# Will this change to a Trainium2 kernel pass its check?

The kernel runs 3 model parts in a row (ditl, santa, persimmon) on the 8 cores of one Trainium2 chip. It is written with Tile and Bass and kept as a source tree under src/, which a build step joins into one file. The check builds it, runs it in the instruction-level simulator with the race detector on, and compares the outputs with a reference. The source before the change passes.

## The change

~~~diff
--- a/src/ditl/layer.py
+++ b/src/ditl/layer.py
@@ -69,6 +69,7 @@
     load_next(env)
     ffn.up(env, m)
     weights.down(env, range(2, 8))
+    santa_weights.up(env, (0, 1, 2))
     ffn.down(env, m)
 def finish(env, cc, slot):
     m = env.ditl
--- a/src/persimmon/keys.py
+++ b/src/persimmon/keys.py
@@ -1,24 +1,19 @@
 from src.common.groups import Groups
-from src.common.section import section
 from src.common.types import BF16
-def unit(env, s, groups, n):
+def units(env, s, ns, banks):
     nc, c = env.nc, env.consts
-    pair = env.stream.get(f"c_k{n // 4}")[:, 2 * (n % 4) : 2 * (n % 4) + 2, :]
-    def matmuls(bank):
-        for i in range(8):
-            last = nc.tensor.transpose(bank.bitcast(BF16)[:, i * 128 : (i + 1) * 128], pair[:, i // 4, (i % 4) * 128 : (i % 4 + 1) * 128], c.ident[:])
-        return last
-    eng, up, copy = ((nc.vector, s.dve, nc.vector.tensor_copy), (nc.scalar, s.act, nc.scalar.copy))[n % 2 and n < 11]
-    groups.run(matmuls, (eng, up, lambda bank: [copy(pair.rearrange("p g f -> p (g f)"), bank.bitcast(BF16))]))
-def free(env, s, ns, banks):
-    kr = [env.stream.get(f"c_k{n // 4}") for n in ns]
-    s.free(s.pe, env.consts.ident, *kr)
-    for up in (s.dve, s.act):
-        s.free(up, *kr, *env.arena.banks(*banks))
-def turn(env, m, ns, which, banks):
-    with section(env, "c_keys", which) as s:
-        groups = Groups(env, s, banks)
-        for n in ns:
-            unit(env, s, groups, n)
-        free(env, s, ns[::4], banks)
+    groups = Groups(env, s, banks)
+    for n in ns:
+        kr = env.stream.get(f"c_k{n // 4}")
+        pair = kr[:, 2 * (n % 4) : 2 * (n % 4) + 2, :]
+        def matmuls(bank):
+            for i in range(8):
+                last = nc.tensor.transpose(bank.bitcast(BF16)[:, i * 128 : (i + 1) * 128], pair[:, i // 4, (i % 4) * 128 : (i % 4 + 1) * 128], c.ident[:])
+            return last
+        eng, up, copy = ((nc.vector, s.dve, nc.vector.tensor_copy), (nc.scalar, s.act, nc.scalar.copy))[n % 2 and n < 11]
+        bank = env.arena.psum[groups.banks[groups.at % len(banks)]]
+        groups.run(matmuls, (eng, up, lambda bank: [copy(pair.rearrange("p g f -> p (g f)"), bank.bitcast(BF16))]))
+        s.free(up, kr, bank)
+        s.free(s.pe, kr)
+    s.free(s.pe, c.ident)
 
--- a/src/persimmon/layer.py
+++ b/src/persimmon/layer.py
@@ -1,5 +1,4 @@
 from src.common import consts, exchange
-from src.common.groups import Groups
 from src.persimmon import keys, ln, out, plan, prepare, proj, scores, softmax, values, weights
 from src.persimmon import rotate as turns
 def load(env):
@@ -8,16 +7,9 @@
 def coefficients(env):
     prepare.coefficients(env, env.persimmon)
     consts.ready_pool(env)
-def turn_keys(env, ns, which, banks=(6, 7, 4, 5)):
-    keys.turn(env, env.persimmon, ns, which, banks)
-def turn_first_keys(env):
-    groups = []
-    def step(s, n):
-        groups or groups.append(Groups(env, s, (4, 5)))
-        keys.unit(env, s, groups[0], n)
-        if n == 3:
-            keys.free(env, s, [n], (4, 5))
-    return step
+def turn_keys(env):
+    units = iter(range(12))
+    return lambda s, n, banks: keys.units(env, s, [next(units) for _ in range(n)], banks)
 def load_projection(env, i):
     weights.projection(env, i)
 def load_values(env, js):
--- a/src/persimmon/weights.py
+++ b/src/persimmon/weights.py
@@ -1,14 +1,14 @@
 def keys(env, js):
     w = env.ins["persimmon_k_past"].rearrange("b h s d -> (b h s d)").rearrange("(g p f) -> p g f", p=128, f=512)
     for j in js:
-        env.stream.load(f"c_k{j}", [128, 8, 512], lambda t, j=j: [(t[:], w[:, 8 * j : 8 * j + 8, :])], slot=12 + j)
+        env.stream.load(f"c_k{j}", [128, 8, 512], lambda t, j=j: [(t[:], w[:, 8 * j : 8 * j + 8, :])], slot=(6, 12, 7)[j])
 def values(env, js):
     w = env.ins["persimmon_v_past"].rearrange("b h s d -> (b h s d)").rearrange("(g p f) -> p g f", p=128, f=512)
     for j in js:
-        env.stream.load(f"c_v{j}", [128, 8, 512], lambda t, j=j: [(t[:], w[:, 8 * j : 8 * j + 8, :])], slot=(8, 0, 1)[j])
+        env.stream.load(f"c_v{j}", [128, 8, 512], lambda t, j=j: [(t[:], w[:, 8 * j : 8 * j + 8, :])], slot=(8, 4, 5)[j])
 def projection(env, i):
     n = "qkv"[i]
     env.stream.load(f"c_w{n}", [128, 16, 256], lambda t: [(t[:], env.ins[f"persimmon_w_{n}"].rearrange("(p k) c -> p k c", k=16))], slot=9 + i)
 def out(env):
-    env.stream.load("c_o", [128, 16, 256], lambda t: [(t[:], env.ins["persimmon_w_o"].rearrange("(k p) c -> p k c", p=128))], slot=10)
+    env.stream.load("c_o", [128, 16, 256], lambda t: [(t[:], env.ins["persimmon_w_o"].rearrange("(k p) c -> p k c", p=128))], slot=13)
 
--- a/src/santa/layer.py
+++ b/src/santa/layer.py
@@ -14,7 +14,6 @@
     env.pack_b.turn(nc, env.arena.bank(3), env.consts.ident)
     fold.bias(env, m)
     weights.out(env)
-    persimmon_weights.keys(env, (1, 2))
 def give(cc, slot, m, g, t):
     exchange.scatter(cc, slot, getattr(m, f"zo{g}{t}")[:], getattr(m, f"po{g}{t}")[:], "R (S i) f -> S (R i) f", i=16)
 def attention_half(env):
@@ -34,14 +33,15 @@
         out.load(env, m)
         persimmon.load(env)
         env.stream.behind(m.xt1)
-        weights.up(env, range(4))
-        persimmon.turn_keys(env, range(4, 12), 0)
+        weights.up(env, (3,))
+        warm.up(env, 20, 3)
         qkv.first(env, m)
         products = out.Products(env, m)
         attention.early(env, m, products)
         for t in range(3):
             give(cc, 3 + t, m, 0, t)
         qkv.later(env, m)
+        warm.up(env, 6, 3, 2)
         sums(env, 0, 0, (6, 7))
         attention.late(env, m, products, second(env, 0))
         share(env, cc, 9, 0)
@@ -79,25 +79,24 @@
         share(env, cc, 0, 1)
         stream.sent(m.h21a, m.h21b)
         persimmon.coefficients(env)
-        persimmon_weights.keys(env, (0,))
+        persimmon_weights.keys(env, range(3))
+        for i in range(3):
+            persimmon.load_projection(env, i)
         ffn.up(env, m, 0, 3, b_up)
         stream.pause()
+        persimmon.load_values(env, (0,))
         ditl.finish(env, cc, 2)
+        keys = persimmon.turn_keys(env)
         for part in range(4):
-            ffn.up(env, m, 1, part, b_up)
+            ffn.up(env, m, 1, part, b_up, (lambda s: keys(s, 2, (6, 7))) if part else None)
             stream.pause()
-            if part < 3:
-                persimmon.load_projection(env, part)
-            else:
-                persimmon.load_values(env, (0,))
-            if part in (1, 2):
-                out.add_bias(env, m, part - 1, 6, 2)
-        down(env, cc, 3, 1, 2, 0, persimmon.turn_first_keys(env))
+            (lambda: persimmon.load_values(env, (1,)), lambda: persimmon.load_values(env, (2,)), lambda: persimmon.load_output(env), lambda: None)[part]()
+            if part in (0, 1):
+                out.add_bias(env, m, part, 2, 2)
+        down(env, cc, 3, 1, 2, 0, lambda s, n: keys(s, 1, (4, 5)))
         ditl.store(env, 0, 1)
-        persimmon.load_values(env, (1,))
-        down(env, cc, 4, 1, 0, 1, lambda s, n: ffn.add_up(env, m, s, 1, 2, 4, per.work) if n == 2 else None)
+        down(env, cc, 4, 1, 0, 1, lambda s, n: (lambda: keys(s, 1, (2, 3)), lambda: keys(s, 1, (2, 3)), lambda: ffn.add_up(env, m, s, 1, 2, 4, per.work), lambda: None)[n]())
         ditl.store(env, 2, 3)
-        persimmon.load_values(env, (2,))
         down(env, cc, 5, 1, 1, 0, persimmon.norm(env), [lambda: persimmon.share(env, cc, 6)])
         ditl.store(env, 4, 5, 6, 7)
         ffn.sums(env, m, 1, 0, 2, 4)
@@ -127,7 +126,6 @@
         persimmon.rotate(env)
         exchange.switch(env, persimmon.share_rows(env, cc, 0), *(to_core_0(env, cc, 1 + t, 1, t) for t in (2, 0, 1)))
         store(env, 5, 3, 4)
-        persimmon.load_output(env)
         down(env, cc, 5, 0, 1, 0, persimmon.score(env))
         persimmon.base(env)
         persimmon.maxima(env)
--- a/src/santa/plan.py
+++ b/src/santa/plan.py
@@ -1,7 +1,7 @@
 from src.common.types import BF16, F32, KB
 A = 4 * KB
 T = A + 196 * KB
-SLOTS = [A + (100 + 8 * i) * KB for i in range(12)]
+SLOTS = [A + (100 + 8 * i if i < 12 else 8 * i - 20) * KB for i in range(15)]
 ROWS = lambda at: ([128, 2048], BF16, at)
 TABLE = {
     "wf": ([128, 8, 512], BF16, A + 44 * KB),
@@ -33,7 +33,7 @@
     "mix1": ([128, 2, 384], BF16, A + 2 * KB),
     "pairs32": ([128, 128], F32, A + 27 * KB),
     "pairs16": ([128, 128], BF16, A + 27 * KB + 512),
-    "po00": ROWS(SLOTS[5]), "po01": ROWS(SLOTS[5] + 4 * KB), "po02": ROWS(SLOTS[6]),
+    "po00": ROWS(SLOTS[12]), "po01": ROWS(SLOTS[12] + 4 * KB), "po02": ROWS(SLOTS[6]),
     "po10": ROWS(SLOTS[6] + 4 * KB), "po11": ROWS(SLOTS[9]), "po12": ROWS(SLOTS[9] + 4 * KB),
     "zo00": ROWS(SLOTS[10]), "zo01": ROWS(SLOTS[10] + 4 * KB), "zo02": ROWS(SLOTS[11]),
     "zo10": ROWS(SLOTS[11] + 4 * KB), "zo11": ROWS(SLOTS[8]), "zo12": ROWS(SLOTS[8] + 4 * KB),
@@ -52,6 +52,6 @@
     **{f"part0{t}": ROWS(A + (52 + 4 * t) * KB) for t in range(3)},
     **{f"z{t}": ROWS(A + (64 + 4 * t) * KB) for t in range(3)},
     **{f"y1{t}": ([128, 1024], BF16, A + (10, 24, 0)[t] * KB) for t in range(3)},
-    **{f"y0{t}": ([128, 1024], BF16, SLOTS[3] + 2 * t * KB) for t in range(3)},
+    **{f"y0{t}": ([128, 1024], BF16, SLOTS[14] + 2 * t * KB) for t in range(3)},
 }
 
--- a/src/santa/weights.py
+++ b/src/santa/weights.py
@@ -7,8 +7,8 @@
     env.stream.load("b_o", [128, 2, 2048], lambda t: [(t[:], tiled(env.ins["santa_w_o"], 0, 2))], slot=7)
 def up(env, js):
     for j in js:
-        env.stream.load(f"b_up{j}", [128, 16, 256], lambda t, j=j: [(t[:], tiled(env.ins["santa_w_up"], 0, 16, (256 * j, 256 * j + 256)))], slot=j)
+        env.stream.load(f"b_up{j}", [128, 16, 256], lambda t, j=j: [(t[:], tiled(env.ins["santa_w_up"], 0, 16, (256 * j, 256 * j + 256)))], slot=(4, 5, 13, 14)[j])
 def down(env, js):
     for j in js:
-        env.stream.load(f"b_down{j}", [128, 2, 2048], lambda t, j=j: [(t[:], tiled(env.ins["santa_w_down"], 2 * j, 2))], slot=4 + j)
+        env.stream.load(f"b_down{j}", [128, 2, 2048], lambda t, j=j: [(t[:], tiled(env.ins["santa_w_down"], 2 * j, 2))], slot=j)
 
~~~

## Review

The diff moves the slots of b_up, b_down, c_k, c_v and c_o, adds entries 12 to 14, at a lower address, to SLOTS in src/santa/plan.py, and runs persimmon key turns inside santa sections. Which lines of src/ place tiles through SLOTS, load a stream slot, or construct Groups, so that sharers of the moved bytes can be listed?

~~~text
$ grep -rnE 'SLOTS|slot=|Groups\(|class Groups|stream\.(behind|pause|sent)|groups\.at' src
src/ditl/layer.py:47:        env.stream.behind(m.xt0, m.xt1)
src/ditl/layer.py:65:    env.stream.behind(m.mix0, m.mix1)
src/ditl/weights.py:4:    env.stream.load(f"a_mod{part}", [128, cols.stop - cols.start], lambda t: [(t[:], env.ins["ditl_w_mod"][:, cols])], slot=(0, 6)[part])
src/ditl/weights.py:7:        env.stream.load(f"a_{name}{j}", [128, 4, 1024], lambda t, j=j: [(t[:], tiled(env.ins[f"ditl_w_{name}"], 4 * j, 4))], slot=slots[j])
src/ditl/weights.py:9:    env.stream.load("a_qkv", [128, 3, 8, 128], lambda t: [(t[:, i], env.ins[f"ditl_w_{n}"].rearrange("(p k) c -> p k c", k=8)) for i, n in enumerate("qkv")], slot=2)
src/ditl/weights.py:15:        env.stream.load(f"a_up{j}", [128, 8, 512], lambda t, part=part: [(t[:], tiled(env.ins["ditl_w_up"], 0, 8, part))], slot=(10, 11, 0, 1, 2, 3, 4, 5)[j])
src/common/groups.py:1:class Groups:
src/common/stream.py:3:SLOTS = 12
src/common/stream.py:9:        self.sems = [env.tc.alloc_semaphore(f"slot{i}") for i in range(SLOTS + 3)]
src/common/stream.py:30:        at = RING + slot * SLOT if slot < SLOTS else CACHE + (slot - SLOTS) * SLOT
src/santa/layer.py:36:        env.stream.behind(m.xt1)
src/santa/layer.py:50:        env.stream.sent(m.po10, m.po11, m.po12)
src/santa/layer.py:80:        stream.sent(m.h21a, m.h21b)
src/santa/layer.py:84:        stream.pause()
src/santa/layer.py:88:            stream.pause()
src/santa/layer.py:111:    env.stream.sent(part)
src/santa/layer.py:144:        stream.pause()
src/santa/plan.py:4:SLOTS = [A + (100 + 8 * i) * KB for i in range(12)]
src/santa/plan.py:36:    "po00": ROWS(SLOTS[5]), "po01": ROWS(SLOTS[5] + 4 * KB), "po02": ROWS(SLOTS[6]),
src/santa/plan.py:37:    "po10": ROWS(SLOTS[6] + 4 * KB), "po11": ROWS(SLOTS[9]), "po12": ROWS(SLOTS[9] + 4 * KB),
src/santa/plan.py:38:    "zo00": ROWS(SLOTS[10]), "zo01": ROWS(SLOTS[10] + 4 * KB), "zo02": ROWS(SLOTS[11]),
src/santa/plan.py:39:    "zo10": ROWS(SLOTS[11] + 4 * KB), "zo11": ROWS(SLOTS[8]), "zo12": ROWS(SLOTS[8] + 4 * KB),
src/santa/plan.py:55:    **{f"y0{t}": ([128, 1024], BF16, SLOTS[3] + 2 * t * KB) for t in range(3)},
src/santa/weights.py:4:    load("b_kv", [128, 2, 2, 8, 128], lambda t: [(t[:, i], ins[n].rearrange("(h p k) c -> p h k c", **shape)) for i, n in enumerate(("santa_w_k", "santa_w_v"))], slot=8)
src/santa/weights.py:5:    load("b_q", [128, 2, 8, 256], lambda t: [(t[:], ins["santa_w_q"].rearrange("(h p k) c -> p h k c", **shape))], slot=9)
src/santa/weights.py:7:    env.stream.load("b_o", [128, 2, 2048], lambda t: [(t[:], tiled(env.ins["santa_w_o"], 0, 2))], slot=7)
src/santa/weights.py:10:        env.stream.load(f"b_up{j}", [128, 16, 256], lambda t, j=j: [(t[:], tiled(env.ins["santa_w_up"], 0, 16, (256 * j, 256 * j + 256)))], slot=j)
src/santa/weights.py:13:        env.stream.load(f"b_down{j}", [128, 2, 2048], lambda t, j=j: [(t[:], tiled(env.ins["santa_w_down"], 2 * j, 2))], slot=4 + j)
src/santa/ffn.py:35:        groups = Groups(env, s, (4, 5))
src/santa/ffn.py:54:        groups = Groups(env, s, (6, 7))
src/persimmon/layer.py:16:        groups or groups.append(Groups(env, s, (4, 5)))
src/persimmon/plan.py:2:from src.santa.plan import SLOTS
src/persimmon/plan.py:22:    "ys": ([48, 8, 256], BF16, SLOTS[9]),
src/persimmon/weights.py:4:        env.stream.load(f"c_k{j}", [128, 8, 512], lambda t, j=j: [(t[:], w[:, 8 * j : 8 * j + 8, :])], slot=12 + j)
src/persimmon/weights.py:8:        env.stream.load(f"c_v{j}", [128, 8, 512], lambda t, j=j: [(t[:], w[:, 8 * j : 8 * j + 8, :])], slot=(8, 0, 1)[j])
src/persimmon/weights.py:11:    env.stream.load(f"c_w{n}", [128, 16, 256], lambda t: [(t[:], env.ins[f"persimmon_w_{n}"].rearrange("(p k) c -> p k c", k=16))], slot=9 + i)
src/persimmon/weights.py:13:    env.stream.load("c_o", [128, 16, 256], lambda t: [(t[:], env.ins["persimmon_w_o"].rearrange("(k p) c -> p k c", p=128))], slot=10)
src/persimmon/keys.py:20:        groups = Groups(env, s, banks)
~~~

The grep listed the placements, loads and four Groups constructions; ffn.py:54 uses banks (6, 7), which the diff also passes to keys.units inside ffn.up. The hazards named so far are shared slot bytes, queue order of loads, and two Groups on one pair of banks. How does Groups.run choose a bank and wait for its earlier readers, and where does its count begin?

~~~text
$ cat -n src/common/groups.py | sed -n '1,40p'
1	class Groups:
2	    def __init__(self, env, s, banks):
3	        self.env, self.s, self.banks, self.at = env, s, banks, 0
4	        self.freed = {b: None for b in banks}
5	    def run(self, matmuls, *outs):
6	        b = self.banks[self.at % len(self.banks)]
7	        self.at += 1
8	        for count, n in self.freed[b] or ():
9	            self.env.nc.tensor.wait_ge(count.sem, n)
10	        bank = self.env.arena.bank(b)
11	        n = self.s.pe.up(matmuls(bank))
12	        self.freed[b] = []
13	        for engine, count, f in outs:
14	            engine.wait_ge(self.s.pe.sem, n)
15	            for inst in f(bank):
16	                count.up(inst)
17	            self.freed[b].append((count, count.n))
18	        return bank
~~~

The same grep pointed to src/santa/ffn.py:35 and 54 as the Groups that share a section with keys.units in the diff. Where do ffn.up and ffn.down call the extra callback of the diff, which banks are in use then, and which frees follow the callback?

~~~text
$ cat -n src/santa/ffn.py | sed -n '1,75p'
1	from src.common.groups import Groups
2	from src.common.section import section
3	from src.common.types import ACT, ADD
4	from src.santa import config as cfg
5	FIRST, SECOND = [*range(0, 5), *range(8, 13)], [*range(5, 8), *range(13, 16)]
6	def moving(m, g, k):
7	    a, b = tokens(m, g)
8	    return a[:, :, FIRST.index(k), :] if k in FIRST else b[:, :, SECOND.index(k), :]
9	def tokens(m, g):
10	    return ((m.h2s0a, m.h2s0b), (m.h2s1a, m.h2s1b))[g]
11	def weights(env, n, k):
12	    return env.stream.get(f"b_up{n // 2}")[:, k, n % 2 * 128 : n % 2 * 128 + 128]
13	def up_first(env, m, bias):
14	    nc, a = env.nc, env.arena
15	    with section(env, "b_up0", 0) as s:
16	        for ks in (FIRST, SECOND):
17	            for n in range(4):
18	                for k in ks:
19	                    last = nc.tensor.matmul(a.bank(4 + n)[:, 0:384], weights(env, n, k), moving(m, 0, k), start=k == FIRST[0], stop=k == SECOND[-1])
20	                if ks is SECOND:
21	                    nc.scalar.wait_ge(s.pe.sem, s.pe.up(last))
22	                    s.act.up(gelu(env, m, s, 0, n, a.bank(4 + n), bias))
23	                    s.free(s.act, *a.banks(4 + n))
24	                    if n % 2:
25	                        s.free(s.act, getattr(m, f"hid0{n // 2}"))
26	        env.stream.go(nc.tensor)
27	        s.free(s.pe, *tokens(m, 0), *(env.stream.get(f"b_up{j}") for j in range(2)))
28	        s.free(s.act, m.cols)
29	def gelu(env, m, s, g, n, bank, bias):
30	    out = getattr(m, f"hid{g}{n // 2}")[:, n % 2, :].rearrange("p (t s i) -> p s t i", t=3, s=8)
31	    return env.nc.scalar.activation(out, bank[:, 0:384].rearrange("p (s t i) -> p s t i", s=8, t=3), ACT.Gelu_apprx_tanh, bias=m.cols[:, bias + n : bias + n + 1])
32	def up(env, m, g, part, bias, between=None):
33	    nc, a = env.nc, env.arena
34	    with section(env, f"b_up{g}{part}", part % 2) as s:
35	        groups = Groups(env, s, (4, 5))
36	        for n in (2 * part, 2 * part + 1):
37	            def matmuls(bank):
38	                for k in range(cfg.KT):
39	                    last = nc.tensor.matmul(bank[:, 0:384], weights(env, n, k), moving(m, g, k), start=k == 0, stop=k == cfg.KT - 1)
40	                return last
41	            groups.run(matmuls, (nc.scalar, s.act, lambda bank: [gelu(env, m, s, g, n, bank, bias)]))
42	            s.free(s.act, a.psum[4 + n % 2])
43	            if between and n % 2 == 0:
44	                between(s)
45	        if g == 0 and part == 3:
46	            nc.scalar.preload_act_table(ACT.Exp)
47	        env.stream.go(nc.tensor)
48	        s.free(s.pe, *tokens(m, g), env.stream.get(f"b_up{part}"))
49	        s.free(s.act, getattr(m, f"hid{g}{part}"), m.cols)
50	def down(env, m, g, t, which, between=None):
51	    nc, a, hids, part = env.nc, env.arena, [getattr(m, f"hid{g}{i}") for i in range(4)], getattr(m, f"part{g}{t}")
52	    ws = [env.stream.get(f"b_down{j}") for j in range(4)]
53	    with section(env, f"b_down{g}{t}", which) as s:
54	        groups = Groups(env, s, (6, 7))
55	        for nb in range(4):
56	            cols = slice(nb * 512, (nb + 1) * 512)
57	            def matmuls(bank):
58	                for k in range(cfg.HID):
59	                    last = nc.tensor.matmul(bank, hids[k // 2][:, k % 2, t * 128 : (t + 1) * 128], ws[k // 2][:, k % 2, cols], start=k == 0, stop=k == cfg.HID - 1)
60	                return last
61	            groups.run(matmuls, (nc.scalar, s.act, lambda bank: [nc.scalar.copy(part[:, cols], bank)]))
62	            s.free(s.act, a.psum[6 + nb % 2])
63	            out = s.act.n
64	            if between:
65	                between(s, nb)
66	        env.stream.go(nc.tensor)
67	        s.free(s.pe, *hids, *ws)
68	        s.free(s.act, part, at=out)
69	    return part
70	def add_up(env, m, s, g, t, b, stats=None, go=False):
71	    nc, a, z, y, x1 = env.nc, env.arena, getattr(m, f"z{t}"), getattr(m, f"y{g}{t}"), (m.x10, m.x11)[g]
72	    for pair in range(2):
73	        ps, cols = a.bank(b + pair), slice(512 * pair, 512 * pair + 512)
74	        for h in range(2):
75	            at = 512 * (pair + 2 * h)
~~~

groups.py:3-4 starts each Groups at 0 with None as the freed entry of each bank, so four keys.units calls of one unit on banks (4, 5) all take bank 4 without a wait from Groups; ffn.py:62 names one bank per column block in s.free, 6 or 7, and lines 64-65 then call the callback. Hazards: unguarded bank 4 reuse, slot overlap, load queue order. Where are arena.bank, psum, section and free defined?

~~~text
$ grep -rnE 'def (bank|banks|free|section|up|load|get|go|behind|sent|pause|flush|take|release)\b|class |psum' src/common
src/common/warm.py:11:def up(env, n, bank, which=0):
src/common/bias.py:1:def load(eng, rows, vectors):
src/common/section.py:3:class Count:
src/common/section.py:6:    def up(self, inst, by=1):
src/common/section.py:10:class Section:
src/common/section.py:15:    def free(self, count, *tensors, at=None):
src/common/section.py:18:def section(env, name, which=0):
src/common/arena.py:4:class Arena:
src/common/arena.py:10:        pairs = [nc.alloc_psum_tensor(f"pair{i}", [P, 2, BANK], F32) for i in range(2)]
src/common/arena.py:11:        self.psum = [pairs[0], pairs[0], pairs[1], pairs[1], *(nc.alloc_psum_tensor(f"bank{i}", [P, 1, BANK], F32) for i in range(4, 8))]
src/common/arena.py:23:    def bank(self, i, n=1):
src/common/arena.py:24:        return self.psum[i][:, :, :] if n == 2 else self.psum[i][:, i % 2 if i < 4 else 0, :]
src/common/arena.py:25:    def banks(self, *which):
src/common/arena.py:26:        return list({id(self.psum[i]): self.psum[i] for i in which}.values())
src/common/arena.py:27:class Table:
src/common/groups.py:1:class Groups:
src/common/stream.py:6:class Stream:
src/common/stream.py:12:    def behind(self, *sources):
src/common/stream.py:17:    def sent(self, *sources):
src/common/stream.py:20:    def pause(self):
src/common/stream.py:27:    def go(self, engine):
src/common/stream.py:29:    def load(self, name, shape, srcs, slot):
src/common/stream.py:39:    def get(self, name):
src/common/columns.py:2:class Pack:
src/common/columns.py:5:    def load(self, eng, name, vector):
src/common/env.py:3:class Env:
src/common/exchange.py:5:class Due:
~~~

arena.py:11-24 shows that bank returns a plain view and adds no wait, and that banks 0-1 and 2-3 each are one tensor. Bank 4 reuse then depends on what a section does at entry and at each free. How do Count.up and Section.free record releases in src/common/section.py, and do they wait on anything in mid-section?

~~~text
$ cat -n src/common/section.py | sed -n '1,50p'
1	from contextlib import contextmanager
2	ENGINES = ("pe", "act", "dve", "pool", "sp")
3	class Count:
4	    def __init__(self, sem):
5	        self.sem, self.n = sem, 0
6	    def up(self, inst, by=1):
7	        inst.then_inc(self.sem, by)
8	        self.n += by
9	        return self.n
10	class Section:
11	    def __init__(self, sems, done):
12	        self.done = done
13	        for name, sem in zip(ENGINES, sems):
14	            setattr(self, name, Count(sem))
15	    def free(self, count, *tensors, at=None):
16	        self.done.setdefault((count.sem, count.n if at is None else at), []).extend(t[:] for t in tensors)
17	@contextmanager
18	def section(env, name, which=0):
19	    done = {}
20	    s = Section(env.sems[which], done)
21	    with env.tc.tile_critical(name=name, done=done):
22	        yield s
23	        for e in ENGINES:
24	            c = getattr(s, e)
25	            if c.n:
26	                done.setdefault((c.sem, c.n), [])
~~~

The class listing of the same grep also placed the slot loads in src/common/stream.py:6-39. The open hazard there is byte overlap and load order after b_up, b_down, c_k, c_v and c_o move. Where do RING and CACHE lie, and which queue issues each load?

~~~text
$ cat -n src/common/stream.py | sed -n '1,50p'
1	from src.common.types import BF16, KB
2	SLOT = 8 * KB
3	SLOTS = 12
4	RING = 104 * KB
5	CACHE = 80 * KB
6	class Stream:
7	    def __init__(self, env):
8	        self.env, self.loads = env, {}
9	        self.sems = [env.tc.alloc_semaphore(f"slot{i}") for i in range(SLOTS + 3)]
10	        self.gate, self.held = env.tc.alloc_semaphore("gate"), 0
11	        self.paused = env.tc.alloc_semaphore("paused")
12	    def behind(self, *sources):
13	        sp = self.env.nc.sync
14	        with self.env.tc.tile_critical(name="behind", done={(self.paused, 1): [t[:] for t in sources]}):
15	            sp.clobber_nop([sp.lower_ap(t[:]) for t in sources])
16	            sp.nop().then_inc(self.paused, 1)
17	    def sent(self, *sources):
18	        self.held += 1
19	        self.behind(*sources)
20	    def pause(self):
21	        self.held += 1
22	        with self.env.tc.tile_critical(name="pause", done={(self.paused, 1): []}):
23	            self.env.nc.sync.wait_ge(self.gate, self.held)
24	            self.env.nc.sync.nop().then_inc(self.paused, 1)
25	    def close(self):
26	        self.behind(*{t.name: t for t in self.loads.values()}.values())
27	    def go(self, engine):
28	        engine.nop().then_inc(self.gate, 1)
29	    def load(self, name, shape, srcs, slot):
30	        at = RING + slot * SLOT if slot < SLOTS else CACHE + (slot - SLOTS) * SLOT
31	        t = self.env.arena.place(f"w_{name}", shape, BF16, at)
32	        parts, done, sem = srcs(t), {}, self.sems[slot]
33	        with self.env.tc.tile_critical(name=f"load_{name}", done=done):
34	            for view, src in parts:
35	                self.env.nc.sync.dma_start(out=view, in_=src).then_inc(sem, 16)
36	            done[(sem, 16 * len(parts))] = [t[:]]
37	        self.loads[name] = t
38	        return t
39	    def get(self, name):
40	        return self.loads[name]
~~~

The diff changes load order and callbacks in src/santa/layer.py, and the first grep put pause and sent at lines 50, 80, 84, 88, 111 and 144. Which calls surround the down calls whose callbacks run one keys unit at a time on banks (4, 5) and (2, 3)?

~~~text
$ cat -n src/santa/layer.py | sed -n '60,122p'
60	    m = env.santa
61	    for i, part in enumerate("ab"):
62	        src = getattr(m, f"h2{g}{part}")
63	        exchange.gather(cc, slot + i, getattr(m, f"h2s{g}{part}")[:], src[:], "R p k i -> S p R k i")
64	        if i == 0:
65	            exchange.settle(env, src)
66	def up_half(env):
67	    tc, m, c, stream, per = env.tc, env.santa, env.consts, env.stream, env.persimmon
68	    b_up, one = env.pack_b.at["b_up"][0], second(env, 1)
69	    ffn.up_first(env, m, b_up)
70	    sums(env, 1, 2, (1, 3))
71	    landing = [t[:] for t in ffn.tokens(m, 1)] + [env.y0_all[:, :, :], m.z0[:], m.z1[:], m.z2[:], per.hs[:]]
72	    def level(s):
73	        one.spread(s)
74	        one.level(s)
75	    ffn.up(env, m, 0, 2, b_up, level)
76	    with tc.collective(replica_groups=ALL, shared_outs=landing, sems=7) as cc:
77	        with section(env, "b_ln2", 1) as s:
78	            one.turn(s)
79	        share(env, cc, 0, 1)
80	        stream.sent(m.h21a, m.h21b)
81	        persimmon.coefficients(env)
82	        persimmon_weights.keys(env, (0,))
83	        ffn.up(env, m, 0, 3, b_up)
84	        stream.pause()
85	        ditl.finish(env, cc, 2)
86	        for part in range(4):
87	            ffn.up(env, m, 1, part, b_up)
88	            stream.pause()
89	            if part < 3:
90	                persimmon.load_projection(env, part)
91	            else:
92	                persimmon.load_values(env, (0,))
93	            if part in (1, 2):
94	                out.add_bias(env, m, part - 1, 6, 2)
95	        down(env, cc, 3, 1, 2, 0, persimmon.turn_first_keys(env))
96	        ditl.store(env, 0, 1)
97	        persimmon.load_values(env, (1,))
98	        down(env, cc, 4, 1, 0, 1, lambda s, n: ffn.add_up(env, m, s, 1, 2, 4, per.work) if n == 2 else None)
99	        ditl.store(env, 2, 3)
100	        persimmon.load_values(env, (2,))
101	        down(env, cc, 5, 1, 1, 0, persimmon.norm(env), [lambda: persimmon.share(env, cc, 6)])
102	        ditl.store(env, 4, 5, 6, 7)
103	        ffn.sums(env, m, 1, 0, 2, 4)
104	        ffn.sums(env, m, 1, 1, 2, 2)
105	def down(env, cc, slot, g, t, which, between=None, ahead=()):
106	    m = env.santa
107	    part = ffn.down(env, m, g, t, which, between)
108	    for f in ahead:
109	        f()
110	    exchange.scatter(cc, slot, getattr(m, f"z{t}")[:], part[:], "R (S i) f -> S (R i) f", i=16)
111	    env.stream.sent(part)
112	def to_core_0(env, cc, slot, g, t):
113	    y, rows = getattr(env.santa, f"y{g}{t}"), (slice(16 * t + 64 * h, 16 * t + 64 * h + 16) for h in range(2))
114	    whole = env.y1[3 * g + t]
115	    return exchange.to_core_0(cc, slot, [([whole[h, r] for r in range(8)], y[at, :]) for h, at in enumerate(rows)], [whole[:, :, :, :]])
116	def store(env, *tiles):
117	    for tile in tiles:
118	        with exchange.on_core_0(env):
119	            rows = env.outs[1][128 * tile : 128 * tile + 128, :]
120	            for h in range(2):
121	                env.nc.sync.dma_start(out=rows[:, 1024 * h : 1024 * h + 1024].rearrange("(r i) f -> r i f", i=16), in_=env.y1[tile][h])
122	def down_half(env):
~~~

Section.free only appends to done, so section.py:15-16 adds no wait inside a section; stream.py:5 and 30 put slots 12 to 14 at 80 to 104 KB, and in the diff down(3) calls keys after every column block and down(4) after the first two. Both mechanisms need library rules: what does docs/ say about PSUM or SBUF accesses inside tile_critical, releases through done, and the race detector?

~~~text
$ grep -rnE 'def tile_critical|tile_critical\(|race.?detect|[Rr]ace detector|happens.before|vector clock' docs
(library or docs, not printed)
~~~

stream.py:5 and 30 with A = 4 KB in src/santa/plan.py:2 make slot 12 start at A plus 76 KB. The overlap hazard turns on the other tenants of A plus 76 to A plus 100 KB and of slots 0 to 7. Which santa tiles does the plan place there beside po00, y0 and the streamed weights?

~~~text
$ cat -n src/santa/plan.py | sed -n '1,58p'
1	from src.common.types import BF16, F32, KB
2	A = 4 * KB
3	T = A + 196 * KB
4	SLOTS = [A + (100 + 8 * i) * KB for i in range(12)]
5	ROWS = lambda at: ([128, 2048], BF16, at)
6	TABLE = {
7	    "wf": ([128, 8, 512], BF16, A + 44 * KB),
8	    "ga": ([128, 2, 2, 8], BF16, A + 58 * KB + 512),
9	    "ga32": ([128, 2, 2, 8], F32, A + 58 * KB + 576),
10	    "fold": ([128, 2, 256], F32, A + 59 * KB),
11	    "rows": ([44, 128], BF16, A + 43 * KB),
12	    "cols": ([128, 44], F32, T + 6688),
13	    "bias": ([128, 4], F32, T + 6880),
14	    "work": ([128, 64], F32, A + 8 * KB),
15	    "brow": ([128, 1024], BF16, A),
16	    "xn": ([128, 1024], BF16, A + 6 * KB),
17	    **{f"xt{g}": ([128, 8, 48], BF16, A + 40 * KB + 768 * g) for g in range(2)},
18	    "xs0": ([128, 8, 8, 48], BF16, A + 12 * KB),
19	    "xs1": ([128, 8, 8, 48], BF16, A + 18 * KB),
20	    "kv": ([128, 2, 96], BF16, A + 42 * KB),
21	    "kvs": ([128, 8, 2, 96], BF16, A + 64 * KB),
22	    "q": ([128, 2, 768], BF16, A + 28 * KB),
23	    "kt": ([128, 768], BF16, A + 31 * KB),
24	    "vt": ([128, 768], BF16, A + 32 * KB + 512),
25	    "v": ([128, 6, 128], BF16, A + 34 * KB),
26	    "p": ([128, 3, 768], BF16, A + 35 * KB + 512),
27	    "pt": ([128, 2, 768], BF16, A + 24 * KB),
28	    "mixq": ([128, 2, 128], BF16, A + 5 * KB),
29	    "nm": ([128, 12], F32, A + 5 * KB + 512),
30	    "sums": ([128, 12], F32, A + 5 * KB + 576),
31	    "rec": ([128, 12], F32, A + 5 * KB + 640),
32	    "mix0": ([128, 2, 384], BF16, A + 3 * KB + 512),
33	    "mix1": ([128, 2, 384], BF16, A + 2 * KB),
34	    "pairs32": ([128, 128], F32, A + 27 * KB),
35	    "pairs16": ([128, 128], BF16, A + 27 * KB + 512),
36	    "po00": ROWS(SLOTS[5]), "po01": ROWS(SLOTS[5] + 4 * KB), "po02": ROWS(SLOTS[6]),
37	    "po10": ROWS(SLOTS[6] + 4 * KB), "po11": ROWS(SLOTS[9]), "po12": ROWS(SLOTS[9] + 4 * KB),
38	    "zo00": ROWS(SLOTS[10]), "zo01": ROWS(SLOTS[10] + 4 * KB), "zo02": ROWS(SLOTS[11]),
39	    "zo10": ROWS(SLOTS[11] + 4 * KB), "zo11": ROWS(SLOTS[8]), "zo12": ROWS(SLOTS[8] + 4 * KB),
40	    "x10": ([128, 1024], F32, A + 12 * KB),
41	    "x11": ([128, 1024], F32, A + 16 * KB),
42	    "xn20": ([128, 1024], BF16, A + 20 * KB),
43	    "xn21": ([128, 1024], BF16, A + 22 * KB),
44	    **{f"h2{g}a": ([128, 10, 48], BF16, A + (6, 24)[g] * KB) for g in range(2)},
45	    **{f"h2{g}b": ([128, 6, 48], BF16, A + (6, 24)[g] * KB + 960) for g in range(2)},
46	    "h2s1a": ([128, 8, 10, 48], BF16, A + 40 * KB),
47	    "h2s1b": ([128, 8, 6, 48], BF16, A + 47 * KB + 512),
48	    "h2s0a": ([128, 8, 10, 48], BF16, A + 52 * KB),
49	    "h2s0b": ([128, 8, 6, 48], BF16, A + 59 * KB + 512),
50	    **{f"hid{g}{i}": ([128, 2, 384], BF16, A + (28 + 6 * g) * KB + 1536 * i) for g in range(2) for i in range(4)},
51	    **{f"part1{t}": ROWS(A + (40 + 4 * t) * KB) for t in range(3)},
52	    **{f"part0{t}": ROWS(A + (52 + 4 * t) * KB) for t in range(3)},
53	    **{f"z{t}": ROWS(A + (64 + 4 * t) * KB) for t in range(3)},
54	    **{f"y1{t}": ([128, 1024], BF16, A + (10, 24, 0)[t] * KB) for t in range(3)},
55	    **{f"y0{t}": ([128, 1024], BF16, SLOTS[3] + 2 * t * KB) for t in range(3)},
56	}
~~~

The diff loads b_up0 to b_up2 ahead in src/ditl/layer.py after weights.down(env, range(2, 8)), into slots 4, 5 and 13. The order hazard is that SP could block there on a tenant released only by later SP work. Which ditl loads and sections stand around that point?

~~~text
$ cat -n src/ditl/layer.py | sed -n '36,95p'
36	        exchange.gather(cc, 2, m.xs1[:], m.xt1[:], "R p k i -> S p R k i")
37	        consts.build_rest(env)
38	        qkv.prepare(env, m)
39	        qkv.fold(env, m, 1)
40	        pack.turn(nc, env.arena.bank(7), c.ident)
41	        pack.out(nc, m.bmod[:], "b_mod", "b_up")
42	        consts.build_sums(env)
43	        warm.up(env, 6, 5)
44	        qkv.first(env, m)
45	        attention.early(env, m)
46	        qkv.second(env, m)
47	        env.stream.behind(m.xt0, m.xt1)
48	        weights.mod(env, 1)
49	        weights.out(env)
50	        weights.up(env, range(0, 6))
51	        attention.run(env, m)
52	        exchange.gather(cc, 3, m.z1[:], m.part1[:], "R i f -> S R (i f)")
53	        for g, mix in enumerate((m.mix0, m.mix1)):
54	            exchange.scatter(cc, 4, m.mixes[:, :, g, :], mix[:], "R p (S i) -> S p R i", wait=g == 1, acquire=m.mixes[:])
55	        mod.gate(env, m, 0, 0)
56	        mod.columns(env, m, 1)
57	        warm.up(env, 13, 7, 0)
58	def feed_forward_half(env, load_next):
59	    m = env.ditl
60	    out.run(env, m)
61	    mod.gate(env, m, 1, 0)
62	    warm.up(env, 3, 7, 0)
63	    out.norm_second(env, m)
64	    warm.up(env, 4, 7)
65	    env.stream.behind(m.mix0, m.mix1)
66	    weights.up(env, (6, 7))
67	    weights.down(env, (0, 1))
68	    santa_weights.projections(env)
69	    load_next(env)
70	    ffn.up(env, m)
71	    weights.down(env, range(2, 8))
72	    ffn.down(env, m)
73	def finish(env, cc, slot):
74	    m = env.ditl
75	    exchange.switch(env, exchange.to_core_0(cc, slot, [([env.y0_all[r] for r in range(8)], m.y[:])], [env.y0_all[:, :, :]]))
76	def store(env, *tiles):
77	    for tile in tiles:
78	        p = tokens.partition(tile)
79	        with exchange.on_core_0(env):
80	            rows = env.outs[0][128 * tile : 128 * tile + 128, :].rearrange("(r i) f -> r i f", i=16)
81	            env.nc.sync.dma_start(out=rows, in_=env.y0_all[:, p : p + 16, :])
~~~

The docs grep pointed to docs/trainium-docs/programming-models/02-tile.md:118-140 and to memories/02-psum.md:206: Tile puts no waits between a critical body's own instructions, and the simulator's race detector reports accesses of two engines to one PSUM bank and quadrant that nothing orders, also where their bytes differ. How does Tile treat tensors named in done more than once or reused in the same section, and would it refuse that?

~~~text
$ cat -n docs/trainium-docs/programming-models/02-tile.md | sed -n '114,180p'
(library or docs, not printed)
~~~

02-tile.md:118-172 showed that Tile puts no waits between a critical body's own instructions, and that with done= a tile listed at more than one semaphore value counts as done once all of these values are reached. Which tiles of the ditl and persimmon plans lie on the moved slots or at 80 to 104 KB?

~~~text
$ grep -rnE '^ +("[a-z0-9_]+"|\*\*\{f).*(\b[6-9][0-9]\b|\b1[0-9][0-9]\b)[^"]*KB|"[a-z0-9_]+":.*SLOTS\[|^[A-Z]+ = .*KB' src
src/ditl/plan.py:2:A = 4 * KB
src/ditl/plan.py:5:    "x1": ([128, 1024], F32, A + 2 * KB),
src/ditl/plan.py:6:    "xn": ([128, 1024], BF16, A + 6 * KB),
src/ditl/plan.py:7:    "work": ([128, 64], F32, A + 8 * KB),
src/ditl/plan.py:8:    "own": ([128, 32], F32, A + 8 * KB + 256),
src/ditl/plan.py:9:    "cond": ([1, 128], BF16, A + 40 * KB),
src/ditl/plan.py:10:    "th": ([1, 128], F32, A + 41 * KB),
src/ditl/plan.py:11:    "srow": ([1, 128], BF16, A + 42 * KB),
src/ditl/plan.py:12:    "sc": ([128, 1], BF16, A + 8 * KB + 448),
src/ditl/plan.py:13:    "cols": ([128, 48], F32, A + 8 * KB + 480),
src/ditl/plan.py:14:    "bmod": ([128, 80], F32, A + 8 * KB + 672),
src/ditl/plan.py:15:    "rows": ([80, 128], BF16, A + 9 * KB + 32),
src/ditl/plan.py:16:    "part0": ([16, 128], BF16, A + 9 * KB + 288),
src/ditl/plan.py:17:    "part1": ([32, 128], BF16, A + 9 * KB + 544),
src/ditl/plan.py:18:    "y": ([128, 1024], BF16, A + 10 * KB),
src/ditl/plan.py:19:    "pt": ([128, 2, 8, 512], BF16, A + 12 * KB),
src/ditl/plan.py:20:    "xs0": ([128, 8, 8, 64], BF16, A + 12 * KB),
src/ditl/plan.py:21:    "xs1": ([128, 8, 8, 64], BF16, A + 20 * KB),
src/ditl/plan.py:22:    **{f"hid{i}": ([128, 8, 128], BF16, A + (28 + 2 * i) * KB) for i in range(4)},
src/ditl/plan.py:23:    "wf": ([128, 3, 8, 128], BF16, A + 28 * KB),
src/ditl/plan.py:24:    **{f"xt{g}": ([128, 8, 64], BF16, A + (34 + g) * KB) for g in range(2)},
src/ditl/plan.py:25:    "sh": ([128, 8], BF16, A + 36 * KB),
src/ditl/plan.py:26:    "bm1": ([128, 2, 8], BF16, A + 36 * KB + 32),
src/ditl/plan.py:27:    "qkb": ([128, 2], F32, A + 36 * KB + 64),
src/ditl/plan.py:28:    "b3": ([1, 3, 128], BF16, A + 36 * KB + 128),
src/ditl/plan.py:29:    "vrow": ([1, 128], BF16, A + 36 * KB + 896),
src/ditl/plan.py:30:    "brow": ([128, 1024], BF16, A + 76 * KB),
src/ditl/plan.py:31:    "q": ([128, 2, 2, 8, 64], BF16, A + 44 * KB),
src/ditl/plan.py:32:    "k": ([128, 2, 2, 8, 64], BF16, A + 48 * KB),
src/ditl/plan.py:33:    "v": ([128, 8, 2, 65], BF16, A + 52 * KB),
src/ditl/plan.py:34:    "mw": ([128, 4, 128], BF16, A + 54 * KB + 256),
src/ditl/plan.py:35:    "mixq": ([128, 8, 128], BF16, A + 55 * KB + 256),
src/ditl/plan.py:36:    "rec": ([128, 4, 4], F32, A + 57 * KB + 256),
src/ditl/plan.py:37:    "mx": ([128, 2, 4], F32, A + 57 * KB + 320),
src/ditl/plan.py:38:    "mix0": ([128, 512], BF16, A + 58 * KB),
src/ditl/plan.py:39:    "mix1": ([128, 512], BF16, A + 59 * KB),
src/ditl/plan.py:40:    "mixes": ([128, 8, 2, 64], BF16, A + 60 * KB),
src/ditl/plan.py:41:    "h2": ([128, 8, 128], BF16, A + 62 * KB),
src/ditl/plan.py:42:    "gate0": ([128, 1024], F32, A + 68 * KB),
src/ditl/plan.py:43:    "gate1": ([128, 1024], F32, A + 72 * KB),
(120 lines in all)
~~~

The listing showed the ditl plan rows: brow at A plus 76 KB is in slot 12, and b_up2 goes to slot 13, which starts at A plus 84 KB. It was cut at 40 of 120 lines, so persimmon tiles on moved slots stay open. Bank 4 reuse is decided by the lines read. Does the check report unordered accesses to that bank?

## Verdict

1. The change replaces Groups objects kept across units by a new one per keys.units call, and runs units inside santa ffn sections.
2. Before, turn_first_keys kept one Groups on banks (4, 5), so groups.py:8-9 made PE wait for a bank's earlier copy.
3. Now the units of parts 1 to 3 (two each, 0 to 5) take banks 6 and 7 once per section. down(3) calls keys(s, 1, (4, 5)) at each of four column blocks (ffn.py:55-65). Each new Groups has at = 0 and freed None (groups.py:3-4), so units 6, 7, 8 and 9 all transpose into bank 4 unguarded.
4. Unit 6 is copied on DVE, unit 7 on ACT. In block 1, ffn's own group takes bank 7 for the first time and waits for nothing. No PE wait orders unit 7's transposes behind unit 6's DVE read. At block 2 PE waits for block 0's ACT copy, not for unit 7's. Units 10 and 11 likewise both take bank 2 in down(4).
5. s.free only fills done (section.py:15-16). Tile adds no waits between the body's own instructions, and arena.bank is a plain view, so the build likely accepts it.
6. Slots: santa's tiles below slot 12 end at A + 76 KB, po, zo and y0 lie in SLOTS, and cols and bias lie above A + 196 KB; ditl brow is in slot 12, b_up2 in slot 13. Persimmon's plan and SP blocking are not fully closed and stay open, weighed lower.
7. Heaviest risk: the bank 4 overwrite, a data race.

Forecast: data race.

## The check

~~~text
tile_stack_ditl_santa_persimmon.py: 50 modules, 2054 lines
E   concourse.bass_interp.WorkerRaceCondition: Worker process crashed during simulation: 1 (exit code 1), 2 (exit code 1), 3 (exit code 1), 4 (exit code 1), 5 (exit code 1), 6 (exit code 1), 7 (exit code 1), 8 (exit code 1)
E   Worker 1 raised bass_rust.PsumBankConflict: PSUM bank conflict (core 0): PE WRITE(bank4) and the earlier DVE READ(bank4) both use PSUM bank 4, partitions 0-31, and nothing orders them: the earlier instruction is DVE instruction #260 and engine PE is only synchronized with DVE instructions through #259. Two engines may not access one 2048-byte PSUM bank within the same 32-partition quadrant at the same time, reads included and whether or not their bytes overlap (here partitions 0-127 on DVE and 0-127 on PE): the bank is one single-ported RAM per partition and the hardware does not arbitrate. On trn2 the NEFF runs to completion and NRT reports TRAINIUM_NC_ERROR_TYPE_PSUM_COLLISION (NRT_EXEC_COMPLETED_WITH_ERR, code 1004), a colliding read can return corrupted data and a colliding Activation or DVE write is mostly dropped; measured for every pairing of a PE write, an Activation read or write and a DVE read or write in one block, clean across quadrants and across banks. Order the two with a semaphore wait, or put them on different banks. (neuron-cc's scheduler fences such pairs, in a
E   Prior Instruction I-3794 : DVE TensorCopy wait:S[pe0]>=82 out=[dt.bfloat16@timed_kernel/w_c_k1_3249_set+2048:[[4096, 128], [1, 1024]]] in=[dt.bfloat16@bank4_set:[[1024, 128], [1, 1024]]]  update:S[dve0]++1 layer=timed_kernel
E   Current Instruction I-3805 :  PE Matmult out=[dt.bfloat16@bank4_set:[[1024, 128], [1, 128]]] in=[dt.bfloat16@timed_kernel/const_ident_192_set:[[128, 128], [1, 128]], dt.bfloat16@timed_kernel/w_c_k1_3249_set+3072:[[4096, 128], [1, 128]]] start_tensor_calc=True stop_tensor_calc=True is_transpose=True tile_size=(128, 128) tile_position=(0, 0)  layer=timed_kernel
E   Prior READ AP: PhysicalAccessPattern(ap=[[1024, 128], [1, 1024]], offset=0, dtype=dt.bfloat16, dynamic_ap_info=None, memref='bank4', memsetref='bank4_set', shape_register=None, bass_ap=None)
E   Current WRITE AP: PhysicalAccessPattern(ap=[[1024, 128], [1, 128]], offset=0, dtype=dt.bfloat16, dynamic_ap_info=None, memref='bank4', memsetref='bank4_set', shape_register=None, bass_ap=None)
E   Prior Instruction Traceback:
E     File "test_sim_stack_ditl_santa_persimmon.py", line 1161, in test_tile_stack_ditl_santa_persimmon
E       _rtest()
E     File "test_sim_stack_ditl_santa_persimmon.py", line 867, in test_tile_stack_ditl_santa_persimmon
E       _ret = tile_stack_ditl_santa_persimmon_kernel(tc, ins, outs)
E     File "src/main.py:24, in tile_stack_ditl_santa_persimmon_kernel
E       schedule__run(env)
E     File "src/schedule.py:8, in schedule__run
E       santa_layer__up_half(env)
E     File "src/santa/layer.py:96, in santa_layer__up_half
E       santa_layer__down(env, cc, 3, 1, 2, 0, lambda s, n: keys(s, 1, (4, 5)))
E     File "src/santa/layer.py:106, in santa_layer__down
E       part = santa_ffn__down(env, m, g, t, which, between)
E     File "src/santa/ffn.py:65, in santa_ffn__down
E       between(s, nb)
E     File "src/santa/layer.py:96, in <lambda>
E       santa_layer__down(env, cc, 3, 1, 2, 0, lambda s, n: keys(s, 1, (4, 5)))
E     File "src/persimmon/layer.py:12, in <lambda>
E       return lambda s, n, banks: persimmon_keys__units(env, s, [next(units) for _ in range(n)], banks)
E     File "src/persimmon/keys.py:15, in persimmon_keys__units
E       groups.run(matmuls, (eng, up, lambda bank: [copy(pair.rearrange("p g f -> p (g f)"), bank.bitcast(common_types__BF16))]))
E     File "src/common/groups.py:15, in run
E       for inst in f(bank):
E     File "src/persimmon/keys.py:15, in <lambda>
E       groups.run(matmuls, (eng, up, lambda bank: [copy(pair.rearrange("p g f -> p (g f)"), bank.bitcast(common_types__BF16))]))
E   Current Instruction Traceback:
E     File "test_sim_stack_ditl_santa_persimmon.py", line 1161, in test_tile_stack_ditl_santa_persimmon
E       _rtest()
E     File "test_sim_stack_ditl_santa_persimmon.py", line 867, in test_tile_stack_ditl_santa_persimmon
E       _ret = tile_stack_ditl_santa_persimmon_kernel(tc, ins, outs)
E     File "src/main.py:24, in tile_stack_ditl_santa_persimmon_kernel
E       schedule__run(env)
E     File "src/schedule.py:8, in schedule__run
E       santa_layer__up_half(env)
...
E       n = self.s.pe.up(matmuls(bank))
E     File "src/persimmon/keys.py:11, in matmuls
E       last = nc.tensor.transpose(bank.bitcast(common_types__BF16)[:, i * 128 : (i + 1) * 128], pair[:, i // 4, (i % 4) * 128 : (i % 4 + 1) * 128], c.ident[:])
E   (The other workers' errors are in this exception's `raised`, and on stderr.)
1 failed
~~~

## Finding the cause

The check reported PsumBankConflict on bank 4: a DVE copy on w_c_k1 against a later PE transpose, both from down(3) through keys.units, so the question about bank 4 is answered. One possible cure is to keep one Groups per section. Which lines of src/ call keys.units, turn_keys or keys(s, and with which banks?

~~~text
$ grep -rnE 'turn_keys|keys\.units|keys\(s,|def units|turn_first_keys|keys\.(turn|unit|free)\(|persimmon import|Groups' src
src/common/groups.py:1:class Groups:
src/santa/layer.py:5:from src.persimmon import layer as persimmon
src/santa/layer.py:6:from src.persimmon import weights as persimmon_weights
src/santa/layer.py:89:        keys = persimmon.turn_keys(env)
src/santa/layer.py:91:            ffn.up(env, m, 1, part, b_up, (lambda s: keys(s, 2, (6, 7))) if part else None)
src/santa/layer.py:96:        down(env, cc, 3, 1, 2, 0, lambda s, n: keys(s, 1, (4, 5)))
src/santa/layer.py:98:        down(env, cc, 4, 1, 0, 1, lambda s, n: (lambda: keys(s, 1, (2, 3)), lambda: keys(s, 1, (2, 3)), lambda: ffn.add_up(env, m, s, 1, 2, 4, per.work), lambda: None)[n]())
src/santa/ffn.py:1:from src.common.groups import Groups
src/santa/ffn.py:35:        groups = Groups(env, s, (4, 5))
src/santa/ffn.py:54:        groups = Groups(env, s, (6, 7))
src/persimmon/proj.py:2:from src.persimmon import config as cfg
src/persimmon/layer.py:2:from src.persimmon import keys, ln, out, plan, prepare, proj, scores, softmax, values, weights
src/persimmon/layer.py:3:from src.persimmon import rotate as turns
src/persimmon/layer.py:10:def turn_keys(env):
src/persimmon/layer.py:12:    return lambda s, n, banks: keys.units(env, s, [next(units) for _ in range(n)], banks)
src/persimmon/ln.py:3:from src.persimmon import config as cfg
src/persimmon/prepare.py:3:from src.persimmon import config as cfg
src/persimmon/rotate.py:3:from src.persimmon import config as cfg
src/persimmon/softmax.py:3:from src.persimmon import config as cfg
src/persimmon/out.py:3:from src.persimmon import config as cfg
src/persimmon/keys.py:1:from src.common.groups import Groups
src/persimmon/keys.py:3:def units(env, s, ns, banks):
src/persimmon/keys.py:5:    groups = Groups(env, s, banks)
~~~

The callers of the units also decide where the groups could be kept, and src/persimmon/keys.py is the file that the traceback names at line 15. Does anything else there depend on the list of banks?

~~~text
$ cat -n src/persimmon/keys.py | sed -n '1,25p'
1	from src.common.groups import Groups
2	from src.common.types import BF16
3	def units(env, s, ns, banks):
4	    nc, c = env.nc, env.consts
5	    groups = Groups(env, s, banks)
6	    for n in ns:
7	        kr = env.stream.get(f"c_k{n // 4}")
8	        pair = kr[:, 2 * (n % 4) : 2 * (n % 4) + 2, :]
9	        def matmuls(bank):
10	            for i in range(8):
11	                last = nc.tensor.transpose(bank.bitcast(BF16)[:, i * 128 : (i + 1) * 128], pair[:, i // 4, (i % 4) * 128 : (i % 4 + 1) * 128], c.ident[:])
12	            return last
13	        eng, up, copy = ((nc.vector, s.dve, nc.vector.tensor_copy), (nc.scalar, s.act, nc.scalar.copy))[n % 2 and n < 11]
14	        bank = env.arena.psum[groups.banks[groups.at % len(banks)]]
15	        groups.run(matmuls, (eng, up, lambda bank: [copy(pair.rearrange("p g f -> p (g f)"), bank.bitcast(BF16))]))
16	        s.free(up, kr, bank)
17	        s.free(s.pe, kr)
18	    s.free(s.pe, c.ident)
~~~

The down(4) lambda of the diff runs keys on banks (2, 3) and then ffn.add_up on bank base 4 in the same section, and add_up began at src/santa/ffn.py:70. Does add_up touch banks 2 and 3, or count on an engine in a way that would upset a Groups kept for the section?

~~~text
$ cat -n src/santa/ffn.py | sed -n '70,110p'
70	def add_up(env, m, s, g, t, b, stats=None, go=False):
71	    nc, a, z, y, x1 = env.nc, env.arena, getattr(m, f"z{t}"), getattr(m, f"y{g}{t}"), (m.x10, m.x11)[g]
72	    for pair in range(2):
73	        ps, cols = a.bank(b + pair), slice(512 * pair, 512 * pair + 512)
74	        for h in range(2):
75	            at = 512 * (pair + 2 * h)
76	            last = nc.tensor.matmul(ps[64 * h : 64 * h + 64], env.consts.fold[:, 48 * t : 48 * t + 64], z[:, at : at + 512], start=True, stop=True)
77	        if go and pair:
78	            env.stream.go(nc.tensor)
79	        nc.vector.wait_ge(s.pe.sem, s.pe.up(last))
80	        n = s.dve.up(nc.vector.tensor_tensor(out=y[:, cols], in0=ps, in1=x1[:, cols], op=ADD))
81	        if stats is not None:
82	            nc.vector.wait_ge(s.dve.sem, n)
83	            s.dve.up(nc.vector.bn_stats(out=stats[:, 6 * pair : 6 * pair + 6], in_=y[:, cols]))
84	            s.free(s.dve, stats)
85	    s.free(s.dve, *a.banks(b, b + 1), y, x1)
86	    s.free(s.pe, z, env.consts.fold)
87	def sums(env, m, g, t, which, b, go=False):
88	    with section(env, f"b_sum{g}{t}", which) as s:
89	        add_up(env, m, s, g, t, b, go=go)
~~~

The grep showed that src/santa/layer.py calls for units at four places, in lines 91, 96 and 98 (twice), and add_up at ffn.py:70-86 uses bank base 4 there, so not banks 2 and 3. Does one Groups per section, kept by turn_keys, order every reuse of a bank and let the check pass?

The message names PE WRITE and the earlier DVE READ of bank 4 with nothing ordering them, in down(3) at src/santa/layer.py:96. There ffn.py:65 calls keys after each column block, and keys.py:5 builds a new Groups each time. Its at is 0 and its freed entries are None (groups.py:3-4), so every one-unit call of down(3) takes bank 4 and groups.py:8-9 waits for nothing. Unit 6, on c_k1, is copied by DVE; unit 7, also on c_k1, is transposed by PE into bank 4 one block later without a wait for that copy. The line of the change that set it off is the Groups construction inside keys.units, which replaced the Groups that turn_first_keys kept across its steps. Units 10 and 11 share bank 2 in the same way.

~~~diff
--- a/src/persimmon/keys.py
+++ b/src/persimmon/keys.py
@@ -1,8 +1,6 @@
-from src.common.groups import Groups
 from src.common.types import BF16
-def units(env, s, ns, banks):
+def units(env, s, ns, groups):
     nc, c = env.nc, env.consts
-    groups = Groups(env, s, banks)
     for n in ns:
         kr = env.stream.get(f"c_k{n // 4}")
         pair = kr[:, 2 * (n % 4) : 2 * (n % 4) + 2, :]
@@ -11,7 +9,7 @@
                 last = nc.tensor.transpose(bank.bitcast(BF16)[:, i * 128 : (i + 1) * 128], pair[:, i // 4, (i % 4) * 128 : (i % 4 + 1) * 128], c.ident[:])
             return last
         eng, up, copy = ((nc.vector, s.dve, nc.vector.tensor_copy), (nc.scalar, s.act, nc.scalar.copy))[n % 2 and n < 11]
-        bank = env.arena.psum[groups.banks[groups.at % len(banks)]]
+        bank = env.arena.psum[groups.banks[groups.at % len(groups.banks)]]
         groups.run(matmuls, (eng, up, lambda bank: [copy(pair.rearrange("p g f -> p (g f)"), bank.bitcast(BF16))]))
         s.free(up, kr, bank)
         s.free(s.pe, kr)
--- a/src/persimmon/layer.py
+++ b/src/persimmon/layer.py
@@ -1,4 +1,5 @@
 from src.common import consts, exchange
+from src.common.groups import Groups
 from src.persimmon import keys, ln, out, plan, prepare, proj, scores, softmax, values, weights
 from src.persimmon import rotate as turns
 def load(env):
@@ -8,8 +9,12 @@
     prepare.coefficients(env, env.persimmon)
     consts.ready_pool(env)
 def turn_keys(env):
-    units = iter(range(12))
-    return lambda s, n, banks: keys.units(env, s, [next(units) for _ in range(n)], banks)
+    units, groups = iter(range(12)), {}
+    def step(s, n, banks):
+        if s not in groups:
+            groups[s] = Groups(env, s, banks)
+        keys.units(env, s, [next(units) for _ in range(n)], groups[s])
+    return step
 def load_projection(env, i):
     weights.projection(env, i)
 def load_values(env, js):
~~~

The bank 4 conflict should go: in down(3) the units alternate between banks 4 and 5, and units 8 and 9 wait for the copies of units 6 and 7. In down(4) they use banks 2 and 3. The check likely passes; persimmon tiles on the moved slots were not read and are the remaining risk.

~~~text
tile_stack_ditl_santa_persimmon.py: 50 modules, 2057 lines
Relative error of output 0 in the simulator: 2.409e-03
Relative error of output 1 in the simulator: 4.859e-03
Relative error of output 2 in the simulator: 5.126e-03
1 passed
~~~

The fix was run again with one part left out at a time (lines of the changed kernel):
- src/persimmon/keys.py:1: not needed, the check passes without it.
- src/persimmon/keys.py:3: needed; without it: E   NameError: name 'groups' is not defined
- src/persimmon/keys.py:5: needed; without it: E   NameError: name 'banks' is not defined
- src/persimmon/keys.py:14: needed; without it: E   NameError: name 'banks' is not defined
- src/persimmon/layer.py:2: needed; without it: E   NameError: name 'Groups' is not defined
- src/persimmon/layer.py:11: needed; without it: E   AttributeError: 'tuple' object has no attribute 'banks'

What is left of the fix, which passes:

~~~diff
--- a/src/persimmon/keys.py
+++ b/src/persimmon/keys.py
@@ -1,8 +1,7 @@
 from src.common.groups import Groups
 from src.common.types import BF16
-def units(env, s, ns, banks):
+def units(env, s, ns, groups):
     nc, c = env.nc, env.consts
-    groups = Groups(env, s, banks)
     for n in ns:
         kr = env.stream.get(f"c_k{n // 4}")
         pair = kr[:, 2 * (n % 4) : 2 * (n % 4) + 2, :]
@@ -11,7 +10,7 @@
                 last = nc.tensor.transpose(bank.bitcast(BF16)[:, i * 128 : (i + 1) * 128], pair[:, i // 4, (i % 4) * 128 : (i % 4 + 1) * 128], c.ident[:])
             return last
         eng, up, copy = ((nc.vector, s.dve, nc.vector.tensor_copy), (nc.scalar, s.act, nc.scalar.copy))[n % 2 and n < 11]
-        bank = env.arena.psum[groups.banks[groups.at % len(banks)]]
+        bank = env.arena.psum[groups.banks[groups.at % len(groups.banks)]]
         groups.run(matmuls, (eng, up, lambda bank: [copy(pair.rearrange("p g f -> p (g f)"), bank.bitcast(BF16))]))
         s.free(up, kr, bank)
         s.free(s.pe, kr)
--- a/src/persimmon/layer.py
+++ b/src/persimmon/layer.py
@@ -1,4 +1,5 @@
 from src.common import consts, exchange
+from src.common.groups import Groups
 from src.persimmon import keys, ln, out, plan, prepare, proj, scores, softmax, values, weights
 from src.persimmon import rotate as turns
 def load(env):
@@ -8,8 +9,12 @@
     prepare.coefficients(env, env.persimmon)
     consts.ready_pool(env)
 def turn_keys(env):
-    units = iter(range(12))
-    return lambda s, n, banks: keys.units(env, s, [next(units) for _ in range(n)], banks)
+    units, groups = iter(range(12)), {}
+    def step(s, n, banks):
+        if s not in groups:
+            groups[s] = Groups(env, s, banks)
+        keys.units(env, s, [next(units) for _ in range(n)], groups[s])
+    return step
 def load_projection(env, i):
     weights.projection(env, i)
 def load_values(env, js):
~~~

## Why

In the changed kernel, src/persimmon/keys.py built a new Groups in every units call. In down(3) each call brought one unit, so each began at bank 4 with no recorded copies (groups.py:3-4), and groups.py:8-9 gave PE nothing to wait for. The check raised PsumBankConflict: PE's transpose for unit 7 wrote bank 4, and nothing ordered it behind DVE's copy of unit 6 from that bank. The version that keeps one Groups per section in turn_keys passed. It brings back both the alternation of banks and the waits for earlier copies; the runs do not separate the two.

In these runs, key units turned in one section held when a single Groups served them all, and failed where successive calls in down(3) each started a fresh one on the same bank.

Read before the verdict: src/common/groups.py:1-40, src/santa/ffn.py:1-75, src/common/section.py:1-50, src/common/stream.py:1-50, src/santa/layer.py:60-122, src/santa/plan.py:1-58, src/ditl/layer.py:36-95, docs/trainium-docs/programming-models/02-tile.md:114-180.
